# Will this change to a Trainium2 kernel pass its check?

The kernel runs 4 model parts in a row (falcon, t5enc, olmo, t5dec) on the 8 cores of one Trainium2 chip. It is written with Tile and Bass and kept as a source tree under src/, which a build step joins into one file. The check builds it, runs it in the instruction-level simulator with the race detector on, and compares the outputs with a reference. The source before the change passes.

## The change

~~~diff
--- a/src/common/glu.py
+++ b/src/common/glu.py
@@ -2,6 +2,7 @@
 from src.common.chains import busy
 from src.common.dims import ALU, BF, F32, KT, P
 from src.common.partial import PartialRows
+from src.common.pipeline import Evacuation, Group
 from src.common.proj import COLUMN
 class Glu:
     def __init__(self, k, func, tiles, ht, part, spot, take, weights):
@@ -12,18 +13,27 @@
         k, gates = self.k, self.k.slots("gate", 2048, 2)
         for chunk in self.part.chunks(4):
             n = (chunk[1] - chunk[0]) * P
+            moving = lambda kt: proj.moving(self.ht, chunk, kt)
             for m in range(self.tiles):
-                gate, up, opened = self.banks.next([P, n], F32), self.banks.next([P, n], F32), gates.next([P, n], F32)
-                for out, w in ((gate, self.w_gate), (up, self.w_up)):
-                    proj.accumulate(k, out[:], [(w.part(kt, m * P, (m + 1) * P), proj.moving(self.ht, chunk, kt)) for kt in range(KT)])
-                k.act.activation(out=opened[:], in_=gate[:], func=self.func)
-                k.dve.tensor_tensor(out=self.hid[:, m, chunk[0] * P : chunk[1] * P], in0=up[:], in1=opened[:], op=ALU.mult)
+                tokens = slice(chunk[0] * P, chunk[1] * P)
+                k.pipeline.run(k, opened_pair(k, self.func, (self.w_gate, self.w_up), m, moving, self.ht, self.banks, gates.next([P, n], F32), self.hid, tokens))
                 yield busy(2 * KT * n * COLUMN)
     def down(self):
         first = self.part.first
         lhs = lambda i, slot: self.hid[:, i, (slot - first) * P : (slot - first + 1) * P]
-        self.rows = PartialRows(self.k, self.part, lhs, self.w_down, self.tiles, self.take)
+        self.rows = PartialRows(self.k, self.part, self.hid, lhs, self.w_down, self.tiles, self.take)
         yield from self.rows.run(self.banks)
+def opened_pair(k, func, weights, m, moving, source, banks, opened, hid, tokens):
+    n = opened.shape[-1]
+    gate, up = banks.next([P, n], F32), banks.next([P, n], F32)
+    pairs = lambda w: [(w.part(kt, m * P, (m + 1) * P), moving(kt)) for kt in range(KT)]
+    reads = lambda w: [source, *(w.of(kt, m * P) for kt in range(KT))]
+    opens = lambda: k.act.activation(out=opened[:], in_=gate[:], func=func)
+    joins = lambda: k.dve.tensor_tensor(out=hid[:, m, tokens], in0=up[:], in1=opened[:], op=ALU.mult)
+    return [
+        Group(gate, gate[:], pairs(weights[0]), reads(weights[0]), Evacuation("act", opens, [opened])),
+        Group(up, up[:], pairs(weights[1]), reads(weights[1]), Evacuation("dve", joins, [opened, hid], behind="act")),
+    ]
 def weights(k, layer):
     return [k.stream.use(f"{layer}.{name}") for name in ("w_gate", "w_up", "w_down")]
 
--- a/src/common/heads_out.py
+++ b/src/common/heads_out.py
@@ -2,9 +2,9 @@
 from src.common.partial import PartialRows
 from src.common.parts import SLOTS
 class HeadsOut:
-    def __init__(self, k, part, mixt, w, take, banks, bias=None):
+    def __init__(self, k, part, mixt, w, take, banks, bias=None, bias_tiles=()):
         self.k, self.part, self.mixt, self.banks = k, part, mixt, banks
-        self.rows = PartialRows(k, part, lambda i, slot: mixt[:, i, SLOTS[slot] * P : (SLOTS[slot] + 1) * P], w, 2, take, bias)
+        self.rows = PartialRows(k, part, mixt, lambda i, slot: mixt[:, i, SLOTS[slot] * P : (SLOTS[slot] + 1) * P], w, 2, take, bias, bias_tiles)
         self.waiting, self.pairs, self.running = set(part.blocks), part.pairs(), []
     def done(self, qb, flat):
         self.k.copy(self.mixt[:, :, qb * P : (qb + 1) * P], flat[:])
--- a/src/common/partial.py
+++ b/src/common/partial.py
@@ -1,38 +1,43 @@
 from src.common.chains import busy, idle
 from src.common.dims import BANK, BF, D, F32, P, SHARE
 from src.common.exchange import scatter_rows
-from src.common.proj import COLUMN, accumulate
+from src.common.pipeline import Group
+from src.common.proj import COLUMN
+BANKS = D // BANK
 FLIGHT = 10.0
 class PartialRows:
-    def __init__(self, k, part, lhs, w, k_tiles, take, bias=None):
-        self.k, self.part, self.lhs, self.w, self.k_tiles, self.take, self.bias = k, part, lhs, w, k_tiles, take, bias
-        self.arriving = []
+    def __init__(self, k, part, held, lhs, w, k_tiles, take, bias=None, bias_tiles=()):
+        self.k, self.part, self.held, self.lhs, self.w, self.k_tiles, self.take, self.bias = k, part, held, lhs, w, k_tiles, take, bias
+        self.arriving, self.constants = [], [k.consts.sel, *bias_tiles]
     def groups(self, pair, banks):
         k, (first, count) = self.k, pair
         got = k.receives.next([P, count, D], BF)
         for j in range(count):
-            piece = k.sends.next([P, D], BF)
-            for n in range(D // BANK):
-                out = banks.next([P, BANK], F32)
-                accumulate(k, out[:], [(self.lhs(i, first + j), self.w.part(i, n * BANK, (n + 1) * BANK)) for i in range(self.k_tiles)])
-                k.copy(piece[:, n * BANK : (n + 1) * BANK], out[:])
-                if n == D // BANK - 1:
+            piece, per = k.sends.next([P, D], BF), min(len(banks.places), BANKS)
+            for n in range(0, BANKS, per):
+                k.pipeline.run(k, [self._group(first + j, m, banks, piece) for m in range(n, n + per)])
+                if n + per == BANKS:
                     scatter_rows(k, got[:, j, :], piece[:])
                     if j == count - 1:
                         self.arriving.append((pair, got))
-                yield busy(self.k_tiles * BANK * COLUMN)
+                yield busy(per * self.k_tiles * BANK * COLUMN)
+    def _group(self, slot, n, banks, piece):
+        cols, out = slice(n * BANK, (n + 1) * BANK), banks.next([P, BANK], F32)
+        pairs = [(self.lhs(i, slot), self.w.part(i, cols.start, cols.stop)) for i in range(self.k_tiles)]
+        reads = [self.held, *(self.w.of(i, cols.start) for i in range(self.k_tiles))]
+        return Group(out, out[:], pairs, reads, self.k.copier(piece, piece[:, cols], out[:]))
     def adds(self, banks):
         k, ((first, count), got) = self.k, self.arriving.pop(0)
-        rows = slice(first * SHARE, (first + count) * SHARE)
-        for n in range(D // BANK):
-            cols = slice(n * BANK, (n + 1) * BANK)
-            out = banks.next([P, BANK], F32)
+        rows, per = slice(first * SHARE, (first + count) * SHARE), min(len(banks.places), BANKS)
+        def group(n):
+            cols, out = slice(n * BANK, (n + 1) * BANK), banks.next([P, BANK], F32)
             terms = [(k.consts.sel[:, first + j, rows], got[:, j, cols]) for j in range(count)]
             if self.bias is not None:
                 terms.append(self.bias(n, SHARE * count))
-            accumulate(k, out[rows, :], terms)
-            self.take(rows, cols, out)
-            yield busy(len(terms) * BANK * COLUMN)
+            return Group(out, out[rows, :], terms, [got, *self.constants], self.take(rows, cols, out))
+        for n in range(0, BANKS, per):
+            k.pipeline.run(k, [group(m) for m in range(n, n + per)])
+            yield busy(per * (count + 1) * BANK * COLUMN)
     def run(self, banks):
         for pair in self.part.pairs():
             yield from self.groups(pair, banks)
--- a/src/common/pipeline.py
+++ b/src/common/pipeline.py
@@ -1,6 +1,6 @@
 class Evacuation:
-    def __init__(self, engine, emit, tiles):
-        self.engine, self.emit, self.tiles = engine, emit, tiles
+    def __init__(self, engine, emit, tiles, behind=None):
+        self.engine, self.emit, self.tiles, self.behind = engine, emit, tiles, behind
 class Group:
     def __init__(self, bank, out, pairs, reads, evacuation):
         self.bank, self.out, self.pairs, self.reads, self.evacuation = bank, out, pairs, reads, evacuation
@@ -22,6 +22,8 @@
                 evacuation = group.evacuation
                 engine = k.act if evacuation.engine == "act" else k.dve
                 engine.wait_ge(self.sems["pe"], count["pe"])
+                if evacuation.behind:
+                    engine.wait_ge(self.sems[evacuation.behind], count[evacuation.behind])
                 mark(evacuation.engine, evacuation.emit(), [group.bank, *evacuation.tiles])
             done.update({(self.sems[e], n): list(tiles[e].values()) for e, n in count.items() if n})
         k.shared["last section"] = section
--- a/src/common/residual.py
+++ b/src/common/residual.py
@@ -1,10 +1,8 @@
 from src.common.dims import ALU
+from src.common.pipeline import Evacuation
 def add_to(k, x, out):
     def take(rows, cols, psum):
-        k.dve.tensor_tensor(out=out[rows, cols], in0=psum[rows, :], in1=x[rows, cols], op=ALU.add)
-    return take
-def keep_in(k, out):
-    def take(rows, cols, psum):
-        k.copy(out[rows, cols], psum[rows, :])
+        emit = lambda: k.dve.tensor_tensor(out=out[rows, cols], in0=psum[rows, :], in1=x[rows, cols], op=ALU.add)
+        return Evacuation("dve", emit, [x, out])
     return take
 
--- a/src/common/wide_glu.py
+++ b/src/common/wide_glu.py
@@ -1,7 +1,8 @@
 from src.common import columns
 from src.common.chains import busy, idle
-from src.common.dims import ALU, BF, CORES, F32, KT, P
-from src.common.proj import COLUMN, accumulate
+from src.common.dims import BF, CORES, F32, KT, P
+from src.common.glu import opened_pair
+from src.common.proj import COLUMN
 class WideGlu:
     def __init__(self, k, func, tiles, h, w_gate, w_up, w_down, places):
         self.k, self.func, self.tiles, self.h = k, func, tiles, h
@@ -11,13 +12,9 @@
         banks, gates = k.ring(), k.slots("gate", 1024, 2)
         hid = k.put("hid", [P, self.tiles, n], BF)
         for m in range(self.tiles):
-            gate, up, opened = banks.next([P, n], F32), banks.next([P, n], F32), gates.next([P, n], F32)
-            for out, w in ((gate, self.w_gate), (up, self.w_up)):
-                accumulate(k, out[:], [(w.part(kt, m * P, (m + 1) * P), self.h[:, kt, :]) for kt in range(KT)])
+            k.pipeline.run(k, opened_pair(k, self.func, (self.w_gate, self.w_up), m, lambda kt: self.h[:, kt, :], self.h, banks, gates.next([P, n], F32), hid, slice(0, n)))
             if used:
                 used(m)
-            k.act.activation(out=opened[:], in_=gate[:], func=self.func)
-            k.dve.tensor_tensor(out=hid[:, m, :], in0=up[:], in1=opened[:], op=ALU.mult)
             if m % 2 or m == self.tiles - 1:
                 if first and m == 1:
                     yield first
--- a/src/falcon/layer.py
+++ b/src/falcon/layer.py
@@ -36,12 +36,12 @@
     mixt, x1 = k.put("mixt", [P, 2, c.TOKENS], BF), k.put("x", [P, D], F32)
     bias = lambda i: lambda n, count: (k.consts.pick[32 * n : 32 * n + 2, i, 0:count], bias_rows[32 * n : 32 * n + 2, :])
     def attention(here, part, banks):
-        out = HeadsOut(here, part, mixt, here.stream.use("falcon.w_o"), residual.add_to(here, x, x1), here.ring(banks.proj), bias(0))
+        out = HeadsOut(here, part, mixt, here.stream.use("falcon.w_o"), residual.add_to(here, x, x1), here.ring(banks.proj), bias(0), [k.consts.pick, bias_rows])
         return out, Attention(here, banks, c.HEAD, qkv.q, qkv.keys, qkv.v, lambda qb: qb + 1, lambda h, qb: alibi.of_block(gap, h, qb), 1.0, out.done)
     out, heads = attention(k, FALCON_MAIN, WIDE)
     yield from out.beside(heads.steps(FALCON_MAIN.blocks))
     y = k.shared["y0"] = k.put("yrow", [P, D], BF)
-    adds = Side(tail_adds(k, Side(tail_mlp(k, x1, vecs, bias))))
+    adds = Side(tail_adds(k, Side(tail_mlp(k, x1, vecs, (bias(1), [k.consts.pick, bias_rows])))))
     before = Side(tail_attention(k, qkv, ht2, attention, adds))
     yield fork(before)
     k = k.at("f_out", LOW[:2])
@@ -49,7 +49,7 @@
     ht = yield from normed(k, x1, FALCON_MAIN, norms.layer_norm, c.EPS, vecs["g_m"], vecs["b_m"])
     yield join(before)
     k = k.at("f_mlp", LOW)
-    partial, banks = yield from mlp.steps(k, ht, FALCON_MAIN, "hid", vecs, residual.add_to(k, x1, y), bias(1), adds, late)
+    partial, banks = yield from mlp.steps(k, ht, FALCON_MAIN, "hid", vecs, residual.add_to(k, x1, y), (bias(1), [k.consts.pick, bias_rows]), adds, late)
     yield from partial.finish(banks)
     return y, k.shared["tail mlp"]
 def all_normed(k, x, vecs):
@@ -82,7 +82,7 @@
     k = k.at("f_out", HIGH, "tail")
     ht = yield from normed(k, x1, FALCON_TAIL, norms.layer_norm, c.EPS, vecs["g_m"], vecs["b_m"], "ht2")
     k = k.at("f_mlp", LOW)
-    partial, banks = yield from mlp.steps(k, ht, FALCON_TAIL, "hid2", vecs, residual.add_to(k, x1, k.shared["y0"]), bias(1))
+    partial, banks = yield from mlp.steps(k, ht, FALCON_TAIL, "hid2", vecs, residual.add_to(k, x1, k.shared["y0"]), bias)
     k.stream.done("falcon.w_up", "falcon.w_down")
     yield fork(Side(tail_end(k, partial, banks), True))
 def tail_end(k, partial, banks):
--- a/src/falcon/mlp.py
+++ b/src/falcon/mlp.py
@@ -24,7 +24,7 @@
         yield join(first)
     w_down = k.stream.use("falcon.w_down")
     lhs = lambda i, slot: hid[:, i, (slot - part.first) * P : (slot - part.first + 1) * P]
-    rows = PartialRows(k, part, lhs, w_down, TILES, take, bias)
+    rows = PartialRows(k, part, hid, lhs, w_down, TILES, take, *bias)
     yield from rows.run(banks)
     return rows, banks
 
~~~

## Review

The diff moves several matmul chains into k.pipeline.run and adds a behind field to Evacuation in src/common/pipeline.py. In that hunk, how does run order the tensor engine and the evacuating engines?

~~~text
$ cat -n src/common/pipeline.py | sed -n '1,60p'
1	class Evacuation:
2	    def __init__(self, engine, emit, tiles):
3	        self.engine, self.emit, self.tiles = engine, emit, tiles
4	class Group:
5	    def __init__(self, bank, out, pairs, reads, evacuation):
6	        self.bank, self.out, self.pairs, self.reads, self.evacuation = bank, out, pairs, reads, evacuation
7	class Pipeline:
8	    def __init__(self, k):
9	        self.sems = {name: k.tc.alloc_semaphore(f"pipeline_{name}") for name in ("pe", "act", "dve")}
10	    def run(self, k, groups):
11	        done, count, tiles = {}, dict.fromkeys(self.sems, 0), {name: {} for name in self.sems}
12	        def mark(engine, inst, used):
13	            inst.then_inc(self.sems[engine], 1)
14	            count[engine] += 1
15	            tiles[engine].update({id(t): t for t in used})
16	        with k.tc.tile_critical(sync_engine=k.pe.engine, done=done) as section:
17	            for group in groups:
18	                last = len(group.pairs) - 1
19	                for i, (lhsT, rhs) in enumerate(group.pairs):
20	                    inst = k.pe.matmul(group.out, lhsT=lhsT, rhs=rhs, start=i == 0, stop=i == last)
21	                mark("pe", inst, [group.bank, *group.reads])
22	                evacuation = group.evacuation
23	                engine = k.act if evacuation.engine == "act" else k.dve
24	                engine.wait_ge(self.sems["pe"], count["pe"])
25	                mark(evacuation.engine, evacuation.emit(), [group.bank, *evacuation.tiles])
26	            done.update({(self.sems[e], n): list(tiles[e].values()) for e, n in count.items() if n})
27	        k.shared["last section"] = section
~~~

The lines of run show that an evacuation waits on the count of matmul groups, while the tensor engine waits for no evacuation within one section, so each group of a section needs its own bank. The hazards are a ring with one place, a ring whose length does not divide four, and tiles missing from done. Which lines define or use the rings, places, copier, the pipeline and the sections?

~~~text
$ grep -rnE 'def copier|def copy|def ring|\.ring\(|\.places|pipeline|last section|tile_critical|class Ring|class Banks|def slots|keep_in|PartialRows|HeadsOut\(' src
src/schedule.py:43:        after = k.shared["last section"]
src/schedule.py:47:        after = k.shared["last section"]
src/schedule.py:51:        send(here, "olmo", olmo_config.loads(ins), k.shared["last section"])
src/common/flip.py:6:    banks = k.ring(k.banks[-2:])
src/common/proj.py:2:from src.common.pipeline import Group
src/common/proj.py:29:        k.pipeline.run(k, groups)
src/common/heads_out.py:2:from src.common.partial import PartialRows
src/common/heads_out.py:7:        self.rows = PartialRows(k, part, lambda i, slot: mixt[:, i, SLOTS[slot] * P : (SLOTS[slot] + 1) * P], w, 2, take, bias)
src/common/heads_out.py:31:        self.banks.places = banks.places
src/common/partial.py:6:class PartialRows:
src/common/arena.py:23:class Ring:
src/common/arena.py:25:        self.take, self.places, self.turn = take, places, 0
src/common/arena.py:27:        place = self.places[self.turn % len(self.places)]
src/common/wide_glu.py:8:        self.w_gate, self.w_up, self.w_down, self.places, self.pieces = w_gate, w_up, w_down, places, []
src/common/wide_glu.py:11:        banks, gates = k.ring(), k.slots("gate", 1024, 2)
src/common/wide_glu.py:25:                spot, skip = self.places[len(self.pieces)]
src/common/attention.py:8:        self.scores, self.flips, self.mix_bank = k.ring(banks.scores), k.ring(banks.probs), banks.mix
src/common/show.py:7:    flips = k.ring(k.banks[-2:])
src/common/glu.py:4:from src.common.partial import PartialRows
src/common/glu.py:10:        self.hid, self.banks = k.put(spot, [P, tiles, part.count * P], BF), k.ring()
src/common/glu.py:25:        self.rows = PartialRows(self.k, self.part, lhs, self.w_down, self.tiles, self.take)
src/common/loads.py:4:    with k.tc.tile_critical(sync_engine=queue.engine, done={(sem, 16 * len(moves)): list(tiles)}) as section:
src/common/pipeline.py:9:        self.sems = {name: k.tc.alloc_semaphore(f"pipeline_{name}") for name in ("pe", "act", "dve")}
src/common/pipeline.py:16:        with k.tc.tile_critical(sync_engine=k.pe.engine, done=done) as section:
src/common/pipeline.py:27:        k.shared["last section"] = section
src/common/residual.py:6:def keep_in(k, out):
src/common/kernel.py:3:from src.common.pipeline import Evacuation, Pipeline
src/common/kernel.py:13:        self.pipeline = Pipeline(self)
src/common/kernel.py:21:    def slots(self, spot, size, count, skip=0):
src/common/kernel.py:23:    def ring(self, banks=None):
src/common/kernel.py:28:    def copier(self, tile, out, in_):
src/common/kernel.py:32:    def copy(self, out, in_):
src/t5dec/layer.py:54:    out, banks = k.put(spot, [P, 2, N], BF), k.ring()
src/t5dec/layer.py:62:    v, w, out = k.put("v", [P, 1, HEADS_DIM], BF), k.stream.use("t5dec.w_v"), k.ring(HIGH[2:]).next([P, HEADS_DIM], F32)
src/t5dec/memory.py:17:    flips = k.ring((0, 1))
src/t5dec/memory.py:28:    w_k, banks = k.stream.use("t5dec.w_ck"), k.ring((0, 1, 2))
src/olmo/qkv.py:17:    junk, banks = k.put("junk", [P, HEADS_DIM], F32), k.ring()
src/olmo/qkv.py:35:    flips = k.ring()
src/falcon/layer.py:39:        out = HeadsOut(here, part, mixt, here.stream.use("falcon.w_o"), residual.add_to(here, x, x1), here.ring(banks.proj), bias(0))
src/falcon/layer.py:48:    yield from out.rest(k.ring())
(52 lines in all)
~~~

The grep places ring, slots, copier and copy in src/common/kernel.py, the ring class in src/common/arena.py, and three readers of the last section in src/schedule.py; its list was cut at 40 of 52 lines, so users of keep_in stay open. How do ring, copier and copy in the kernel class behave, and what do they pass for the tiles and banks?

~~~text
$ cat -n src/common/kernel.py | sed -n '1,60p'
1	import copy
2	from src.common.arena import Arena, Ring
3	from src.common.pipeline import Evacuation, Pipeline
4	from src.common.stream import Stream
5	class Kernel:
6	    def __init__(self, tc, ins, outs, sbuf, psum):
7	        self.tc, self.nc, self.ins, self.outs = tc, tc.nc, ins, outs
8	        self.pe, self.act, self.dve, self.pool, self.sp = tc.nc.tensor, tc.nc.scalar, tc.nc.vector, tc.nc.gpsimd, tc.nc.sync
9	        self.arena, self.turns, self.lanes = Arena(sbuf, psum), [0], [0]
10	        self.shared = {}
11	        self.stage, self.banks, self.channel = "start", None, None
12	        self.consts = self.vectors = self.sends = self.receives = None
13	        self.pipeline = Pipeline(self)
14	        self.stream = Stream(self.at("start"), self.sp)
15	    def at(self, stage, banks=None, channel=None):
16	        here = copy.copy(self)
17	        here.stage, here.banks, here.channel = stage, banks or self.banks, channel or self.channel
18	        return here
19	    def put(self, spot, shape, dtype, skip=0):
20	        return self.arena.put(self.stage, spot, shape, dtype, skip)
21	    def slots(self, spot, size, count, skip=0):
22	        return Ring(lambda at, shape, dtype: self.put(spot, shape, dtype, at), [skip + i * size for i in range(count)])
23	    def ring(self, banks=None):
24	        return Ring(self.arena.bank, banks or self.banks)
25	    def turn(self, n=2):
26	        self.turns[0] += 1
27	        return self.turns[0] % n
28	    def copier(self, tile, out, in_):
29	        if self.turn():
30	            return Evacuation("dve", lambda: self.dve.tensor_copy(out, in_), [tile])
31	        return Evacuation("act", lambda: self.act.copy(out, in_), [tile])
32	    def copy(self, out, in_):
33	        if self.turn():
34	            self.dve.tensor_copy(out, in_)
35	        else:
36	            self.act.copy(out, in_)
37	    def dbg(self, name, ap):
38	        d = self.nc.declare_dram_parameter("dbg_" + name, list(ap.shape), ap.dtype, isOutput=True)
39	        self.pool.dma_start(out=d[tuple(slice(None) for _ in ap.shape)], in_=ap)
~~~

The grep showed that src/schedule.py lines 43, 47 and 51 take the last section, which run now replaces far more often after the change. What do those lines send behind that section, and could a load now wait for a section that itself waits for the load?

~~~text
$ cat -n src/schedule.py | sed -n '1,70p'
1	from concourse import mybir
2	from src.common.chains import Driver, Side
3	from src.common.consts import Consts
4	from src.common.dims import BF, HEADS_DIM, P
5	from src.common.kernel import Kernel
6	from src.common.vectors import Vectors
7	from src.falcon import config as falcon_config
8	from src.falcon import layer as falcon
9	from src.olmo import config as olmo_config
10	from src.olmo import layer as olmo
11	from src.t5dec import config as t5dec_config
12	from src.t5dec import layer as t5dec
13	from src.t5dec import memory
14	from src.t5enc import bias
15	from src.t5enc import config as t5enc_config
16	from src.t5enc import layer as t5enc
17	ORDERED = {mybir.EngineType.PE, mybir.EngineType.Activation, mybir.EngineType.DVE, mybir.EngineType.Pool}
18	def run(tc, ins, outs):
19	    with tc.sbuf_pool(name="arena", bufs=1) as sbuf, tc.psum_pool(name="banks", bufs=1) as psum, tc.manual_schedule(engines=ORDERED):
20	        driver = Driver()
21	        driver.run(program(Kernel(tc, ins, outs, sbuf, psum)))
22	def program(k):
23	    ins = k.ins
24	    send = lambda here, prefix, loads, after=None: k.stream.send(here, [(f"{prefix}.{key}", *rest) for key, *rest in loads], after)
25	    k.consts, k.vectors = Consts(k), Vectors(k)
26	    k.sends, k.receives = k.slots("ysend", 4096, 2), k.at("f_attn").slots("yrecv", 8192, 2)
27	    k.shared.update(kc=k.put("kc", [P, 2, t5dec_config.MEMORY], BF), vc=k.put("vc", [P, memory.BLOCKS, HEADS_DIM], BF))
28	    own = falcon.inputs(k.at("f_in"))
29	    slots = k.slots("mrow", 4096, 4)
30	    first = memory.rows_in(k, range(4), slots)
31	    keys, values = t5dec_config.memory_loads(ins)
32	    send(k, "t5dec", [keys])
33	    others = memory.rows_in(k, range(4, memory.BLOCKS), slots)
34	    first_loads = list(falcon_config.loads(ins))
35	    send(k, "falcon", first_loads[:3])
36	    load = k.vectors.load
37	    enc_vecs, olmo_vecs, dec_vecs = load("t5enc", "g_a g_m"), load("olmo", "g_a2 g_m2"), load("t5dec", "g_a g_c g_m", True)
38	    flat = bias.skewed(k)
39	    def soon():
40	        k.vectors.start(k.pool)
41	        bias.skew(k, flat)
42	    def in_qkv():
43	        after = k.shared["last section"]
44	        send(k, "t5dec", [values], after)
45	        send(k, "falcon", first_loads[3:], after)
46	    def in_falcon(here):
47	        after = k.shared["last section"]
48	        send(here, "falcon", falcon_config.late_loads(ins), after)
49	        send(here, "t5enc", t5enc_config.loads(ins), after)
50	    def in_t5enc(here):
51	        send(here, "olmo", olmo_config.loads(ins), k.shared["last section"])
52	    def in_olmo(here):
53	        send(here, "olmo", olmo_config.late_loads(ins))
54	        send(here, "t5dec", t5dec_config.loads(ins))
55	    y, tail = yield from falcon.main(k, *own, Side(memory.steps(k, first + others)), soon, in_qkv, in_falcon)
56	    y, tail = yield from t5enc.main(k, y, tail, flat, enc_vecs, in_t5enc)
57	    y, last = yield from olmo.main(k, y, tail, olmo_vecs, in_olmo)
58	    yield from t5dec.main(k, y, last, dec_vecs, lambda here: send(here, "t5dec", t5dec_config.late_loads(ins)))
~~~

copier names its destination tile and alternates engines as copy does; in_qkv, in_falcon and in_t5enc order their sends behind the last section. A section may hold matmuls that need weights, so a load could block on it. The name k.stream.send leads to src/common/stream.py by the import in kernel.py line 4: how are loads queued and ordered, and what do of and part give?

~~~text
$ cat -n src/common/stream.py | sed -n '1,80p'
1	from src.common import plan
2	from src.common.arena import size_of
3	from src.common.dims import BF, P
4	from src.common.loads import SHORT, burst
5	UNIT = 8 * plan.KB
6	SEMS = 12
7	class Weight:
8	    def __init__(self, cut, per_unit):
9	        self.cut, self.per_unit, self.tiles = cut, per_unit, []
10	    def of(self, kt, lo):
11	        return self.tiles[kt // self.per_unit if self.cut == "tiles" else lo // self.per_unit]
12	    def part(self, kt, lo, hi):
13	        if self.cut == "tiles":
14	            return self.tiles[kt // self.per_unit][:, kt % self.per_unit, lo:hi]
15	        unit = lo // self.per_unit
16	        return self.tiles[unit][:, kt, lo - unit * self.per_unit : hi - unit * self.per_unit]
17	class Unit:
18	    def __init__(self, key, k, source, spot, lo, hi, after):
19	        self.key, self.k, self.source, self.spot, self.lo, self.hi, self.after = key, k, source, spot, lo, hi, after
20	    def meets(self, other):
21	        return self.spot == other.spot and self.lo < other.hi and other.lo < self.hi
22	class Stream:
23	    def __init__(self, k, queue):
24	        self.k, self.queue = k, queue
25	        self.room = plan.SPOTS["stream"][0][1]
26	        self.head, self.turn = 0, 0
27	        self.weights, self.missing, self.waiting, self.live = {}, {}, [], []
28	        self.sems = [k.tc.alloc_semaphore(f"stream{i}") for i in range(SEMS)]
29	    def send(self, k, loads, after=None):
30	        skips = {}
31	        for key, source, cut, spot in loads:
32	            if spot == "rewind":
33	                self.head, spot = 0, "stream"
34	            _, k_tiles, n = source.shape[0], source.shape[1], source.shape[-1]
35	            count, size = (k_tiles, n) if cut == "tiles" else (n, k_tiles)
36	            per_unit = count if len(source.shape) == 4 else min(count, UNIT // (size * size_of(BF)))
37	            self.weights[key] = Weight(cut, per_unit)
38	            for lo in range(0, count, per_unit):
39	                hi = min(lo + per_unit, count)
40	                view = source[:, lo:hi] if cut == "tiles" else source[:, :, lo:hi]
41	                place = spot(lo // per_unit) if callable(spot) else spot
42	                self.waiting.append(Unit(key, k, view, place, *self._bytes(view, place, skips), after))
43	                self.missing[key] = self.missing.get(key, 0) + 1
44	        self._pump()
45	    def _bytes(self, view, spot, skips):
46	        size = size_of(BF)
47	        for n in view.shape[1:]:
48	            size *= n
49	        if spot == "stream":
50	            if self.head + size > self.room:
51	                self.head = 0
52	            lo, self.head = self.head, self.head + size
53	        else:
54	            lo = skips.get(spot, 0)
55	            skips[spot] = lo + size
56	        return lo, lo + size
57	    def done(self, *keys):
58	        self.live = [u for u in self.live if u.key not in keys]
59	        self._pump()
60	    def _pump(self):
61	        while self.waiting and not any(self.waiting[0].meets(u) for u in self.live):
62	            self._start(self.waiting.pop(0))
63	    def _start(self, unit):
64	        shape, source = list(unit.source.shape), unit.source
65	        tile = unit.k.put(unit.spot, shape, BF, unit.lo)
66	        if len(shape) == 4:
67	            moves = [(tile[:, :, j, :], source[:, :, j, :]) for j in range(shape[2])]
68	        elif source.ap[1][0] == shape[2] or shape[2] * size_of(BF) <= SHORT:
69	            moves = [(tile[:], source)]
70	        else:
71	            moves = [(tile[:, j, :], source[:, j, :]) for j in range(shape[1])]
72	        self.load(tile, moves, SHORT, unit.after)
73	        self.weights[unit.key].tiles.append(tile)
74	        self.missing[unit.key] -= 1
75	        self.live.append(unit)
76	    def load(self, tile, moves, most=SHORT, after=None):
77	        sem = self.sems[self.turn % SEMS]
78	        self.turn += 1
79	        burst(self.k, self.queue, sem, [tile], moves, most, after)
80	    def has(self, key):
~~~

The loads that in_qkv, in_falcon and in_t5enc send carry the stored section as after, other sends in src/schedule.py carry none, and weight units are named by of with the same index as part, which closes the naming of weight tiles for units that hold the whole slice. Still open are ring lengths and users of keep_in. Which lines set bank sets, remaining rings and the take callbacks?

~~~text
$ grep -rnE 'keep_in|add_to|\btake\b|places|\b(LOW|HIGH|WIDE|[A-Z_]*BANKS)\b *=|Banks\(|proj=|\.ring\(banks|def take|partial\(|bias_tiles' src
src/common/heads_out.py:5:    def __init__(self, k, part, mixt, w, take, banks, bias=None):
src/common/heads_out.py:7:        self.rows = PartialRows(k, part, lambda i, slot: mixt[:, i, SLOTS[slot] * P : (SLOTS[slot] + 1) * P], w, 2, take, bias)
src/common/heads_out.py:31:        self.banks.places = banks.places
src/common/partial.py:7:    def __init__(self, k, part, lhs, w, k_tiles, take, bias=None):
src/common/partial.py:8:        self.k, self.part, self.lhs, self.w, self.k_tiles, self.take, self.bias = k, part, lhs, w, k_tiles, take, bias
src/common/partial.py:34:            self.take(rows, cols, out)
src/common/arena.py:24:    def __init__(self, take, places):
src/common/arena.py:25:        self.take, self.places, self.turn = take, places, 0
src/common/arena.py:27:        place = self.places[self.turn % len(self.places)]
src/common/arena.py:29:        return self.take(place, shape, dtype)
src/common/wide_glu.py:6:    def __init__(self, k, func, tiles, h, w_gate, w_up, w_down, places):
src/common/wide_glu.py:8:        self.w_gate, self.w_up, self.w_down, self.places, self.pieces = w_gate, w_up, w_down, places, []
src/common/wide_glu.py:25:                spot, skip = self.places[len(self.pieces)]
src/common/plan.py:9:def _at(*places):
src/common/plan.py:10:    return [(offset, int(size * KB), *when.split()) for offset, size, when in places]
src/common/plan.py:81:LOW, HIGH = (0, 1, 2, 3), (4, 5, 6, 7)
src/common/plan.py:85:WIDE = AttentionBanks((0, 2), (4, 5), 6, (7,))
src/common/plan.py:86:TAIL_HIGH = AttentionBanks((4, 6), (2,), 3, HIGH)
src/common/plan.py:87:TAIL_LOW = AttentionBanks((0, 2), (4,), 5, LOW)
src/common/attention.py:8:        self.scores, self.flips, self.mix_bank = k.ring(banks.scores), k.ring(banks.probs), banks.mix
src/common/glu.py:7:    def __init__(self, k, func, tiles, ht, part, spot, take, weights):
src/common/glu.py:8:        self.k, self.func, self.tiles, self.ht, self.part, self.take = k, func, tiles, ht, part, take
src/common/glu.py:25:        self.rows = PartialRows(self.k, self.part, lhs, self.w_down, self.tiles, self.take)
src/common/residual.py:2:def add_to(k, x, out):
src/common/residual.py:3:    def take(rows, cols, psum):
src/common/residual.py:5:    return take
src/common/residual.py:6:def keep_in(k, out):
src/common/residual.py:7:    def take(rows, cols, psum):
src/common/residual.py:9:    return take
src/t5dec/layer.py:10:ONE_BLOCK = AttentionBanks((4, 5), (6,), 7, ())
src/t5dec/layer.py:11:MEMORY = AttentionBanks((4, 0), (6, 2), 7, ())
src/olmo/layer.py:12:MAIN_HIGH = AttentionBanks((4, 5), (6,), 7, ())
src/falcon/layer.py:39:        out = HeadsOut(here, part, mixt, here.stream.use("falcon.w_o"), residual.add_to(here, x, x1), here.ring(banks.proj), bias(0))
src/falcon/layer.py:52:    partial, banks = yield from mlp.steps(k, ht, FALCON_MAIN, "hid", vecs, residual.add_to(k, x1, y), bias(1), adds, late)
src/falcon/layer.py:85:    partial, banks = yield from mlp.steps(k, ht, FALCON_TAIL, "hid2", vecs, residual.add_to(k, x1, k.shared["y0"]), bias(1))
src/falcon/mlp.py:8:def steps(k, ht, part, spot, vecs, take, bias, first=None, late=None):
src/falcon/mlp.py:27:    rows = PartialRows(k, part, lhs, w_down, TILES, take, bias)
src/t5enc/layer.py:13:MAIN_HIGH = AttentionBanks((4, 0), (6, 2), 7, HIGH)
src/t5enc/layer.py:27:        out = HeadsOut(here, part, mixt, here.stream.use("t5enc.w_o"), residual.add_to(here, x, x1), here.ring(banks.proj))
src/t5enc/layer.py:52:    return glu.Glu(k, ACT.Gelu_apprx_tanh, TILES, ht, part, spot, residual.add_to(k, x1, y), glu.weights(k, "t5enc"))
~~~

At lines 16 and 26 of src/common/pipeline.py a section is opened with a sync engine and a done table. Which lines of the documentation define the section and the use of done?

~~~text
$ grep -rnE 'tile_critical|sync_engine|done[:=]|done\b.*sem' docs
(library or docs, not printed)
~~~

WIDE has four fields, the last with one place (7,), LOW and HIGH have four, and empty tuples stand in MAIN_HIGH of olmo and in t5dec; that list named no caller of keep_in. Do the olmo or t5dec files call keep_in or build row sums with an empty or three-place ring?

~~~text
$ grep -rnE 'keep_in|HeadsOut\(|PartialRows\(|Glu\(|\.rest\(|\.beside\(|\.finish\(|f_out|banks\.proj|proj\b.*mix|at\("[a-z0-9_]*(out|mlp)"' src
src/common/heads_out.py:7:        self.rows = PartialRows(k, part, lambda i, slot: mixt[:, i, SLOTS[slot] * P : (SLOTS[slot] + 1) * P], w, 2, take, bias)
src/common/heads_out.py:33:        yield from self.rows.finish(banks)
src/common/plan.py:3:    "start f_in f_qkv f_attn f_out f_mlp e_in e_qkv e_attn e_out e_mlp "
src/common/plan.py:12:    return _at(*((offset, size, when) for when in ("f_attn f_out", "e_attn e_out", "o_attn o_attn", "d_self d_cross")))
src/common/plan.py:14:    return _at((offset, 4, "f_qkv f_out"), (offset, 4, "e_qkv e_out"), (small, 1, "o_qkv o_attn"), (small, 1, "d_self d_cross"))
src/common/plan.py:50:    "vt": _at((QKV + 12 * KB, 4, "f_qkv f_out"), (QKV + 12 * KB, 4, "e_qkv e_qkv")),
src/common/plan.py:60:    "mixt": _at(*((WORK + 20 * KB, 4, when) for when in ("f_attn f_out", "e_attn e_out", "o_attn o_attn", "d_self d_cross"))),
src/common/plan.py:61:    "band": _at((WORK + 24 * KB, 16, "start f_out"), (WORK + 24 * KB, 12, "e_qkv e_out")),
src/common/plan.py:84:        self.scores, self.probs, self.mix, self.proj = scores, probs, mix, proj
src/common/glu.py:25:        self.rows = PartialRows(self.k, self.part, lhs, self.w_down, self.tiles, self.take)
src/common/residual.py:6:def keep_in(k, out):
src/t5dec/layer.py:38:    k = k.at("d_mlp", HIGH)
src/t5dec/layer.py:40:    mlp = WideGlu(k, ACT.Gelu_apprx_tanh, c.TILES, h, use("t5dec.w_gate"), use("t5dec.w_up"), lambda i, r, j: use(f"t5dec.w_down{i}").tiles[0][:, r, j, :], [("hidf", 0), ("hidf", 4096), ("hidf", 8192)])
src/olmo/layer.py:30:    k = k.at("o_out", HIGH)
src/olmo/layer.py:38:    k = k.at("o_mlp", HIGH)
src/olmo/layer.py:40:    mlp = WideGlu(k, ACT.Silu, c.TILES, x1t, *weights, [("hidf", 0), ("hidf", 8192), ("hidf", 16384), ("hidf2", 0)])
src/olmo/layer.py:43:    last = Side(block(k.at("o_mlp", LOW), mlp, 1, x1t, y, vecs))
src/falcon/layer.py:39:        out = HeadsOut(here, part, mixt, here.stream.use("falcon.w_o"), residual.add_to(here, x, x1), here.ring(banks.proj), bias(0))
src/falcon/layer.py:42:    yield from out.beside(heads.steps(FALCON_MAIN.blocks))
src/falcon/layer.py:47:    k = k.at("f_out", LOW[:2])
src/falcon/layer.py:48:    yield from out.rest(k.ring())
src/falcon/layer.py:51:    k = k.at("f_mlp", LOW)
src/falcon/layer.py:53:    yield from partial.finish(banks)
src/falcon/layer.py:67:    k = k.at("f_out", HIGH, "tail")
src/falcon/layer.py:77:    k = k.at("f_out", HIGH, "tail")
src/falcon/layer.py:79:    yield from k.shared["tail"].rest(k.ring())
src/falcon/layer.py:82:    k = k.at("f_out", HIGH, "tail")
src/falcon/layer.py:84:    k = k.at("f_mlp", LOW)
src/falcon/layer.py:89:    yield from partial.finish(banks)
src/falcon/mlp.py:27:    rows = PartialRows(k, part, lhs, w_down, TILES, take, bias)
src/t5enc/layer.py:27:        out = HeadsOut(here, part, mixt, here.stream.use("t5enc.w_o"), residual.add_to(here, x, x1), here.ring(banks.proj))
src/t5enc/layer.py:37:    k = k.at("e_out", HIGH[2:])
src/t5enc/layer.py:38:    yield from out.rest(k.ring())
src/t5enc/layer.py:41:    k = k.at("e_mlp", HIGH)
src/t5enc/layer.py:49:    yield from main_mlp.rows.finish(main_mlp.banks)
src/t5enc/layer.py:52:    return glu.Glu(k, ACT.Gelu_apprx_tanh, TILES, ht, part, spot, residual.add_to(k, x1, y), glu.weights(k, "t5enc"))
src/t5enc/layer.py:54:    k = k.at("e_out", LOW, "tail")
src/t5enc/layer.py:62:    k = k.at("e_out", LOW, "tail")
src/t5enc/layer.py:63:    yield from k.shared["tail"].rest(k.ring())
src/t5enc/layer.py:66:    k = k.at("e_out", LOW, "tail")
(43 lines in all)
~~~

The documentation grep pointed to lines 118 to 160 of 02-tile.md for sections with done. What must be listed under done, and what does Tile do for the instructions of the body?

~~~text
$ cat -n docs/trainium-docs/programming-models/02-tile.md | sed -n '114,172p'
(library or docs, not printed)
~~~

The grep showed definitions only for keep_in, and f_out and e_out rings with two or four places. The page requires whole tiles under done, has Tile hold a body instruction back until prior uses of its tensors are over, and leaves order inside the body to the kernel. Does proj.moving, named by opened_pair's caller, read one tile ht, and how did the old accumulate and the existing groups name their reads?

~~~text
$ cat -n src/common/proj.py | sed -n '1,60p'
1	from src.common.chains import busy
2	from src.common.pipeline import Group
3	from src.common.dims import BF, CORES, F32, KT, P, SHARE
4	COLUMN = 1 / 1950
5	def gathered(ht):
6	    return ht[:].rearrange("p r (b k t) -> p r b k t", k=KT, t=SHARE)
7	def moving(ht, chunk, kt):
8	    return gathered(ht)[:, :, chunk[0] : chunk[1], kt, :].rearrange("p r b t -> p b r t")
9	def in_order(k, ht, count):
10	    out = k.put("xt", [P, KT, count * P], BF)
11	    for b in range(count):
12	        view = out[:, :, b * P : (b + 1) * P].rearrange("p k (r t) -> p k r t", r=CORES)
13	        source = gathered(ht)[:, :, b].rearrange("p r k t -> p k r t")
14	        k.dve.tensor_copy(view[:, 0 : KT // 2], source[:, 0 : KT // 2])
15	        k.act.copy(view[:, KT // 2 :], source[:, KT // 2 :])
16	    return out
17	def accumulate(k, out, pairs):
18	    last = len(pairs) - 1
19	    for i, (lhsT, rhs) in enumerate(pairs):
20	        k.pe.matmul(out, lhsT=lhsT, rhs=rhs, start=i == 0, stop=i == last)
21	def transposed(k, w, columns, ht, chunk, evacuate, banks, at_once=2):
22	    n, columns = (chunk[1] - chunk[0]) * P, list(columns)
23	    for lo in range(0, len(columns), at_once):
24	        groups = []
25	        for m in columns[lo : lo + at_once]:
26	            out = banks.next([P, n], F32)
27	            pairs = [(w.part(kt, m * P, (m + 1) * P), moving(ht, chunk, kt)) for kt in range(KT)]
28	            groups.append(Group(out, out[:], pairs, [ht, *(w.of(kt, m * P) for kt in range(KT))], evacuate(m, out)))
29	        k.pipeline.run(k, groups)
30	        yield busy(len(groups) * KT * n * COLUMN)
~~~

The page lists tiles whole under done, so it matters what the changed groups name. Where are consts.sel, consts.pick and the inputs h and x1t of WideGlu created, as tiles or as views?

~~~text
$ grep -rnE 'self\.(sel|pick)\b|bias_rows *=|\bx1t *=|\bh *=|\bht2? *=|\bx1? *=|x1 *=|\by *=|y0|WideGlu\(|def bank|def put|wide_glu|def block|used\b|def flipped|pool\.tile|release' src
src/common/arena.py:9:    def put(self, stage, spot, shape, dtype, skip=0):
src/common/arena.py:21:    def bank(self, bank, shape, dtype):
src/common/wide_glu.py:7:        self.k, self.func, self.tiles, self.h = k, func, tiles, h
src/common/wide_glu.py:9:    def up(self, first=None, used=None):
src/common/wide_glu.py:17:            if used:
src/common/wide_glu.py:18:                used(m)
src/common/stream.py:83:        assert self.has(key), f"{key} is used before its bytes came free"
src/common/consts.py:15:        self.pick = k.put("pick", [P, 2, 2 * SHARE], BF)
src/common/consts.py:16:        pool.memset(self.pick[:], 0.0)
src/common/consts.py:18:            keep(pool, self.pick[:], [[1, 2], [0, 2 * SHARE]], 32 * n, -1, ALU.not_equal, 1.0)
src/common/consts.py:19:        self.sel = self.causal = None
src/common/consts.py:22:        self.sel = self.k.put("sel", [P, CORES, P], BF)
src/common/consts.py:23:        pool.memset(self.sel[:], 0.0)
src/common/consts.py:25:            keep(pool, self.sel[:, 0, 0:SHARE], [[1, SHARE]], SHARE * r, -1, ALU.not_equal, 1.0)
src/common/consts.py:27:            pool.tensor_copy(self.sel[:, s, s * SHARE : (s + 1) * SHARE], self.sel[:, 0, 0:SHARE])
src/common/vectors.py:4:        self.k, self.used, self.moves = k, 0, []
src/common/vectors.py:11:        tile = self.k.put("vecs", [P, columns], BF, skip=self.used)
src/common/vectors.py:12:        self.used += 32 * ((2 * columns + 31) // 32)
src/common/attention.py:33:        if h == 0:
src/common/attention.py:47:        if h == 0:
src/common/attention.py:52:        if h == self.heads - 1:
src/common/exchange.py:10:    ht = k.put(spot, [P, CORES, count * BLOCK], BF)
src/common/renew.py:13:    ht = gather_blocks(k, spot, hown, part.count, step)
src/common/renew.py:19:    ht = gather_blocks(k, "ht", hown, part.count)
src/common/pipeline.py:12:        def mark(engine, inst, used):
src/common/pipeline.py:15:            tiles[engine].update({id(t): t for t in used})
src/common/kernel.py:19:    def put(self, spot, shape, dtype, skip=0):
src/t5dec/layer.py:7:from src.common.wide_glu import WideGlu
src/t5dec/layer.py:14:    x = y[:, :, 0:N]
src/t5dec/layer.py:18:    h = k.put("h", [P, KT, N], BF)
src/t5dec/layer.py:28:    x1 = k.put("own2", [P, 2, N], F32, skip=512)
src/t5dec/layer.py:29:    h = yield from attend(k, "w_o", ONE_BLOCK, q, keys, v, 1, lambda h, qb: k.consts.causal[:, P:], x_own, x1, vecs["g_c"])
src/t5dec/layer.py:36:    h = yield from attend(k, "w_co", MEMORY, q, k.shared["kc"], k.shared["vc"], c.MEMORY // P, None, x1, x1, vecs["g_m"])
src/t5dec/layer.py:40:    mlp = WideGlu(k, ACT.Gelu_apprx_tanh, c.TILES, h, use("t5dec.w_gate"), use("t5dec.w_up"), lambda i, r, j: use(f"t5dec.w_down{i}").tiles[0][:, r, j, :], [("hidf", 0), ("hidf", 4096), ("hidf", 8192)])
src/t5dec/layer.py:84:    h = k.put("h", [P, KT, N], BF)
src/build.py:177:        return any(x == b or (x not in seen and needs(x, b, seen)) for x in LOADED[a].strong - {a})
src/olmo/layer.py:8:from src.common.wide_glu import WideGlu
src/olmo/layer.py:36:    x1t = k.put("x1t", [P, KT, c.TOKENS], BF)
src/olmo/layer.py:40:    mlp = WideGlu(k, ACT.Silu, c.TILES, x1t, *weights, [("hidf", 0), ("hidf", 8192), ("hidf", 16384), ("hidf2", 0)])
src/olmo/layer.py:42:    y = k.at("d_in").put("xt", [P, KT, c.TOKENS], BF)
(58 lines in all)
~~~

Row groups now reserve up to four banks at once, and the places of the ring in HeadsOut are changed at src/common/heads_out.py line 31, as the earlier grep showed. When do the generators of groups run beside attention, when do the places change, and can a suspended generator keep a stale group size?

~~~text
$ cat -n src/common/heads_out.py | sed -n '1,40p'
1	from src.common.dims import P
2	from src.common.partial import PartialRows
3	from src.common.parts import SLOTS
4	class HeadsOut:
5	    def __init__(self, k, part, mixt, w, take, banks, bias=None):
6	        self.k, self.part, self.mixt, self.banks = k, part, mixt, banks
7	        self.rows = PartialRows(k, part, lambda i, slot: mixt[:, i, SLOTS[slot] * P : (SLOTS[slot] + 1) * P], w, 2, take, bias)
8	        self.waiting, self.pairs, self.running = set(part.blocks), part.pairs(), []
9	    def done(self, qb, flat):
10	        self.k.copy(self.mixt[:, :, qb * P : (qb + 1) * P], flat[:])
11	        self.waiting.discard(qb)
12	        while self.pairs and not self.waiting.intersection(SLOTS[self.pairs[0][0] : sum(self.pairs[0])]):
13	            self.running.append(self.rows.groups(self.pairs.pop(0), self.banks))
14	    def beside(self, attention):
15	        for step in attention:
16	            yield step
17	            if self.running:
18	                extra = next(self.running[0], None)
19	                if extra is None:
20	                    self.running.pop(0)
21	                    if len(self.rows.arriving) > 1:
22	                        self.running.append(self.rows.adds(self.banks))
23	                else:
24	                    yield extra
25	    def flush(self):
26	        while self.running:
27	            yield from self.running.pop(0)
28	            if len(self.rows.arriving) > 1:
29	                yield from self.rows.adds(self.banks)
30	    def rest(self, banks):
31	        self.banks.places = banks.places
32	        yield from self.flush()
33	        yield from self.rows.finish(banks)
~~~

Lines 30 to 33 of src/common/heads_out.py change the ring between steps, and beside advances one generator step at a time. For WIDE, per starts at 1. In the diff, groups computes per again for each block j and adds computes it once, so a grown ring counts from the next block or the next adds. src/common/consts.py lines 19 to 22 create sel later than the constructor, and no printed line places that against PartialRows, so this stays open.

## Verdict

1. The change moves the GLU, row partial and row sum chains from ordinary instructions, which Tile ordered, into sections of k.pipeline.run with done.
2. Order in a section: src/common/pipeline.py lines 19 to 25 make each evacuation wait for its matmuls. The new behind wait makes the DVE multiply wait for the ACT activation that writes opened. By the 02-tile.md page (lines 151 to 157), Tile holds body instructions back for prior uses of their tensors and counts listed semaphores from the entry.
3. Release: the groups list bank, source, held, weights, got, sel, bias tiles, opened, hid, piece, x and out. Weight.of and Weight.part (stream.py lines 10 to 16) choose the same unit.
4. Banks: a section needs distinct banks. The printed rings of the row chains hold 1, 2 or 4 places; per is 1, 2 or 4 and divides the four column groups. WIDE gives 1; a suspended groups generator keeps 1 for the current block and takes the new length at the next. TAIL_HIGH projects into banks that also carry scores; attention steps were not read in full, so a live score bank stays open, likely harmless.
5. Loads: schedule.py lines 42 to 51 wait for a section already emitted, so a cycle is unlikely.
6. Heaviest risk: PartialRows now captures k.consts.sel in its constructor, while consts.py line 19 first sets it to None. Its creation is likely ahead of attention, but this is open. Likely outcome: passes.

Forecast: passes.

## The check

~~~text
tile_stack_falcon_t5_olmo_t5dec_b.py: 46 modules, 1706 lines
Relative error of output 0 in the simulator: 5.224e-03
Relative error of output 1 in the simulator: 6.659e-03
Relative error of output 2 in the simulator: 7.666e-03
Relative error of output 3 in the simulator: 8.632e-03
1 passed
~~~

## What the pass rests on

The check confirmed the forecast: the changed kernel passed with four output errors below 0.9 percent. The open points on sel and score banks did not stop it, though the output does not show why. What does the check report when the DVE multiply loses its wait on the ACT activation?

In opened_pair, the ACT activation writes opened and the DVE multiply reads it in the same section. The page on sections says that Tile adds no waits between the instructions of a body. The multiply's wait on the pe count covers the matmuls of gate and up, but not the activation, which waits on the pe count itself. The behind wait on the act count is what orders the write of opened before its read. Without it, the race detector should find the two accesses unordered.

~~~diff
--- a/src/common/glu.py
+++ b/src/common/glu.py
@@ -32,7 +32,7 @@
     joins = lambda: k.dve.tensor_tensor(out=hid[:, m, tokens], in0=up[:], in1=opened[:], op=ALU.mult)
     return [
         Group(gate, gate[:], pairs(weights[0]), reads(weights[0]), Evacuation("act", opens, [opened])),
-        Group(up, up[:], pairs(weights[1]), reads(weights[1]), Evacuation("dve", joins, [opened, hid], behind="act")),
+        Group(up, up[:], pairs(weights[1]), reads(weights[1]), Evacuation("dve", joins, [opened, hid])),
     ]
 def weights(k, layer):
     return [k.stream.use(f"{layer}.{name}") for name in ("w_gate", "w_up", "w_down")]
~~~

Data race: the build should succeed, and the simulator should stop with a RaceCondition on the gate slot tile opened, between the ACT activation that writes it and the DVE tensor_tensor that reads it.

~~~text
tile_stack_falcon_t5_olmo_t5dec_b.py: 46 modules, 1706 lines
E   concourse.bass_interp.WorkerRaceCondition: Worker process crashed during simulation: 1 (exit code 1), 2 (exit code 1), 3 (exit code 1), 4 (exit code 1), 5 (exit code 1), 6 (exit code 1), 7 (exit code 1), 8 (exit code 1)
E   Worker 1 raised bass_rust.RaceCondition: Single-core race (core 0)
E   READ(gate_773_5171) without proper synchronization with prior op WRITE(gate_773_5171) which is Activation instruction #203, but this READ is only synchronized with Activation instructions through #202.
E   Prior Instruction I-5193 : ACT Activation wait:S[pipeline_act]>=73 out=[dt.float32@gate_773_5171_set:[[256, 128], [1, 256]]] in=[dt.float32@bank_774_5172_set:[[256, 128], [1, 256]], 0, 1, 0] func=ActivationFunctionType.Gelu_apprx_tanh  update:S[pipeline_act]++1 layer=timed_kernel
E   Current Instruction I-5211 : DVE TensorTensor wait:S[pipeline_dve]>=109 out=[dt.bfloat16@hid_772_5170_set:[[1280, 128], [1, 256]]] in=[dt.float32@bank_775_5173_set:[[256, 128], [1, 256]], dt.float32@gate_773_5171_set:[[256, 128], [1, 256]]] op=AluOpType.mult  update:S[pipeline_dve]++1 layer=timed_kernel
E   Prior WRITE AP: PhysicalAccessPattern(ap=[[256, 128], [1, 256]], offset=0, dtype=dt.float32, dynamic_ap_info=None, memref='gate_773_5171', memsetref='gate_773_5171_set', shape_register=None, bass_ap=None)
E   Current READ AP: PhysicalAccessPattern(ap=[[256, 128], [1, 256]], offset=0, dtype=dt.float32, dynamic_ap_info=None, memref='gate_773_5171', memsetref='gate_773_5171_set', shape_register=None, bass_ap=None)
E   Shadow view of prior WRITE:1544
E   Shadow view of current READ:1544
E   Prior Instruction Traceback:
E     File "test_sim_stack_falcon_t5_olmo_t5dec_b.py", line 1161, in test_tile_stack_falcon_t5_olmo_t5dec_b
E       _rtest()
E     File "test_sim_stack_falcon_t5_olmo_t5dec_b.py", line 867, in test_tile_stack_falcon_t5_olmo_t5dec_b
E       _ret = tile_stack_falcon_t5_olmo_t5dec_b_kernel(tc, ins, outs)
E     File "src/main.py:9, in tile_stack_falcon_t5_olmo_t5dec_b_kernel
E       schedule__run(tc, ins, outs)
E     File "src/schedule.py:21, in schedule__run
E       driver.run(schedule__program(common_kernel__Kernel(tc, ins, outs, sbuf, psum)))
E     File "src/common/chains.py:26, in run
E       self._advance(min(ready, key=lambda c: not c.small))
E     File "src/common/chains.py:33, in _advance
E       what, value, chain.small = next(chain.steps)
E     File "src/schedule.py:56, in schedule__program
E       y, tail = yield from t5enc_layer__main(k, y, tail, flat, enc_vecs, in_t5enc)
E     File "src/t5enc/layer.py:43, in t5enc_layer__main
E       for i, step in enumerate(main_mlp.up()):
E     File "src/common/glu.py:19, in up
E       k.pipeline.run(k, common_glu__opened_pair(k, self.func, (self.w_gate, self.w_up), m, moving, self.ht, self.banks, gates.next([common_dims__P, n], common_dims__F32), self.hid, tokens))
E     File "src/common/pipeline.py:27, in run
E       mark(evacuation.engine, evacuation.emit(), [group.bank, *evacuation.tiles])
E     File "src/common/glu.py:31, in <lambda>
E       opens = lambda: k.act.activation(out=opened[:], in_=gate[:], func=func)
E   Current Instruction Traceback:
E     File "test_sim_stack_falcon_t5_olmo_t5dec_b.py", line 1161, in test_tile_stack_falcon_t5_olmo_t5dec_b
E       _rtest()
E     File "test_sim_stack_falcon_t5_olmo_t5dec_b.py", line 867, in test_tile_stack_falcon_t5_olmo_t5dec_b
E       _ret = tile_stack_falcon_t5_olmo_t5dec_b_kernel(tc, ins, outs)
E     File "src/main.py:9, in tile_stack_falcon_t5_olmo_t5dec_b_kernel
E       schedule__run(tc, ins, outs)
E     File "src/schedule.py:21, in schedule__run
...
E     File "src/common/glu.py:32, in <lambda>
E       joins = lambda: k.dve.tensor_tensor(out=hid[:, m, tokens], in0=up[:], in1=opened[:], op=common_dims__ALU.mult)
E   caused by RuntimeError: in instruction I-5211: OpDebugInfo(OpDebugInfoData { op_name: None, tensorizer_id: None, filename: Some("tile_stack_falcon_t5_olmo_t5dec_b.py"), lineno: Some(1113), bass_funcname: Some("common_glu__opened_pair.<locals>.<lambda>"), kernel_name: Some("test_tile_stack_falcon_t5_olmo_t5dec_b:timed_kernel"), 
E   (The other workers' errors are in this exception's `raised`, and on stderr.)
1 failed
~~~

## Why

In opened_pair of src/common/glu.py, the ACT activation writes opened and the DVE multiply reads it inside one section of src/common/pipeline.py. The changed kernel passed with behind="act", which makes DVE wait on pipeline_act at the section's act count. With that argument removed, Worker 1 raised RaceCondition on gate_773_5171: the DVE read was synchronized with Activation instructions only through #202, while #203 wrote the tile. The runs do not isolate the bank rings, the done lists, the capture of k.consts.sel or the loads behind the last section. In these runs, the multiply's read of opened inside a section held with the wait on the activation's count and raced without it; the source before the change, with both instructions outside a section, passed too.

Read before the verdict: src/common/pipeline.py:1-60, src/common/kernel.py:1-60, src/schedule.py:1-70, src/common/stream.py:1-80, docs/trainium-docs/programming-models/02-tile.md:114-172, src/common/proj.py:1-60, src/common/heads_out.py:1-40.
